# Will this change to a Trainium2 kernel pass its check?

The kernel runs 3 model parts in a row (swinl, vae, smol135) on the 8 cores of one Trainium2 chip. It is written with Tile and Bass and kept as a source tree under src/, which a build step joins into one file. The check builds it, runs it in the instruction-level simulator with the race detector on, and compares the outputs with a reference. The source before the change passes.

## The change

~~~diff
--- a/src/schedule.py
+++ b/src/schedule.py
@@ -19,8 +19,8 @@
     small = [*consts.loads(k, 1), *swinl_loads.rows(k), *vae_loads.rows(k)]
     k.sp.wait_ge(k.sem("prep"), 1)
     for i, one in enumerate(swinl_loads.mlp(k)):
-        stream.issue(k, [one, *small[6 * i : 6 * i + 6]])
-    stream.issue(k, vae_loads.all_of(k))
+        stream.issue(k, [one, *small[7 * i : 7 * i + 7]])
+    stream.issue(k, [*vae_loads.first(k), *swinl_loads.down(k), *vae_loads.second(k)])
     stream.issue(k, smol_loads.cache(k, "k"))
     stream.issue(k, smol_loads.attention(k, (k.sem("gn2.in"), 16)))
     stream.issue(k, smol_loads.cache(k, "v", (k.sem("x2r.in"), 16)))
@@ -39,7 +39,8 @@
     hand.pads(k)
     consts.turn(k, 1, B_VECS)
     consts.keep(k, 1, B_VECS)
-    wo.last(k)
+    query.turn_weights(k)
+    wo.group(k, 2)
     ln2.statistics(k)
     ln2.turn(k)
     up.run(k)
@@ -72,16 +73,23 @@
     conv.second(k)
     conv.residual(k)
     prep.rotation(k)
-    query.turn_weights(k)
-    prep.turn_keys(k, (0, 1, 6, 7), 0, (k.sem("x2.dve"), 8))
+    free = (k.sem("x2.dve"), 8)
+    for chunk, bank in enumerate((0, 1, 6, 7)):
+        prep.turn_keys(k, chunk, bank, free)
+    prep.turn_keys(k, 4, 0, (k.sem("keys.act"), 1))
     query.rows_of_x2(k)
     query.norm(k)
     query.project(k)
-    attend.run(k)
+    attend.scores(k)
+    prep.turn_keys(k, 5, 4)
+    prep.turn_keys(k, 6, 5)
+    attend.mix(k)
     vout.run(k)
     vout.send(k, stage1)
 def smol135(k):
     smol_qkv.tokens(k)
+    prep.turn_keys(k, 7, 0)
+    prep.turn_keys(k, 8, 1)
     smol_qkv.norm(k)
     smol_qkv.project(k)
     smol_qkv.rotate(k)
@@ -110,7 +118,7 @@
 FIRST_TOO = FIRST_ONLY | {
     f"smol.{n}" for n in ("kc", "vc", "w_qk", "w_v", "w_o", "w_gu", "w_dn", "onesf", "maskL", "maskR", "own", "sel", "rot", "xo", "q2", "p")
 }
-SECOND_TOO = {"vae.y1", "vae.identf", "ident", "vecs", "mhalf"}
+SECOND_TOO = {"smol.kc", "vae.y1", "vae.identf", "ident", "vecs", "mhalf"}
 def run(tc, ins, outs):
     k = Ctx(tc, ins, outs)
     stage0 = tc.nc.dram_tensor("y0_stage", [1280, 768], BF)
--- a/src/smol135/prep.py
+++ b/src/smol135/prep.py
@@ -1,4 +1,3 @@
-from src.common import pe
 from src.common.consts import vec
 from src.common.dt import ALU
 from src.common.stream import landed
@@ -52,24 +51,19 @@
     for half in (0, 1):
         cols, other = slice(32 * half, 32 * half + 32), slice(32 - 32 * half, 64 - 32 * half)
         k.dve.scalar_tensor_tensor(rot[:, cols], i2[:, other], cosin[:, 1:2], rot[:, cols], ALU.mult, ALU.add).then_inc(s, 1)
-def turn_keys(k, banks, warm, *waits):
+def turn_keys(k, chunk, bank, *waits):
     kc = k.t["smol.kc"].rearrange("p q (i two) e -> p (q i) (two e)", two=2)
-    k.pe.wait_ge(*landed(k, c.L_K))
-    for wait in waits:
+    lo, hi = 8 * chunk, min(8 * chunk + 8, c.BLOCKS)
+    for wait in (landed(k, c.L_K), *waits):
         k.pe.wait_ge(*wait)
-    for chunk in range(9):
-        lo, hi, bank = 8 * chunk, min(8 * chunk + 8, c.BLOCKS), banks[chunk % 4]
-        if chunk >= 4:
-            k.pe.wait_ge(k.sem("keys.dve" if chunk % 2 else "keys.act"), chunk // 2 - 1)
-        pe.warm(k, k.bank[bank], warm)
-        for i in range(lo, hi):
-            last = k.pe.transpose(k.bank16[bank][:, 128 * (i - lo) : 128 * (i - lo + 1)], kc[:, i], k.t["ident"])
-        last.then_inc(k.sem("keys.pe"), 1)
-        out, src = kc[:, lo:hi].rearrange("p i s -> p (i s)"), k.bank16[bank][:, : 128 * (hi - lo)]
-        if chunk % 2:
-            k.dve.wait_ge(k.sem("keys.pe"), chunk + 1)
-            k.dve.tensor_copy(out, src).then_inc(k.sem("keys.dve"), 1)
-        else:
-            k.act.wait_ge(k.sem("keys.pe"), chunk + 1)
-            k.act.copy(out, src).then_inc(k.sem("keys.act"), 1)
+    for i in range(lo, hi):
+        last = k.pe.transpose(k.bank16[bank][:, 128 * (i - lo) : 128 * (i - lo + 1)], kc[:, i], k.t["ident"])
+    last.then_inc(k.sem("keys.pe"), 1)
+    out, src = kc[:, lo:hi].rearrange("p i s -> p (i s)"), k.bank16[bank][:, : 128 * (hi - lo)]
+    if chunk % 2:
+        k.dve.wait_ge(k.sem("keys.pe"), chunk + 1)
+        k.dve.tensor_copy(out, src).then_inc(k.sem("keys.dve"), 1)
+    else:
+        k.act.wait_ge(k.sem("keys.pe"), chunk + 1)
+        k.act.copy(out, src).then_inc(k.sem("keys.act"), 1)
 
--- a/src/smol135/qkv.py
+++ b/src/smol135/qkv.py
@@ -62,6 +62,8 @@
     k.pe.wait_ge(k.sem("smol.rot"), 6)
     k.pe.wait_ge(k.sem("tiles.act"), v.MVT + 2)
     k.pe.wait_ge(k.sem("tiles.dve"), v.MVT + 2)
+    k.pe.wait_ge(k.sem("keys.act"), 5)
+    k.pe.wait_ge(k.sem("keys.dve"), 4)
     for odd in (0, 1):
         rows = slice(64 * odd, 64 * odd + 64)
         heads = t["smol.qkT"][rows].rearrange("p m b -> p (m b)")
--- a/src/swinl/attn.py
+++ b/src/swinl/attn.py
@@ -96,6 +96,7 @@
                 wo.early(k, q - PAIRS + 3)
     wo.early(k, 3)
     mix(k, 2)
+    wo.group(k, 1)
 def dve_program(k):
     nmx, total, rin = k.t["swinl.nmx"], k.t["swinl.sum"], k.t["swinl.rin"]
     for s in range(c.TILES + LAG + 4):
--- a/src/swinl/ln2.py
+++ b/src/swinl/ln2.py
@@ -25,7 +25,7 @@
         k.dve.wait_ge(kept, 2 * part + 2)
         k.dve.wait_ge(power, 2 * part + 2)
         norms.normalize(k, xn[:n, part], x1[:n, part], mv[:n, part, 0:1], rs[:n, part, 0:1]).then_inc(normed, 1)
-    k.pe.wait_ge(k.sem("attn.copy_act"), 6)
+    k.pe.wait_ge(k.sem("kT.act"), 4)
     k.pe.wait_ge(k.sem("vecs"), 4)
     k.pe.wait_ge(k.sem("attn.mixed"), 3)
     for part, n in enumerate(c.PART):
--- a/src/swinl/loads.py
+++ b/src/swinl/loads.py
@@ -29,12 +29,15 @@
     return [*projection(k, c.L_Q, "w_q"), *projection(k, c.L_K, "w_k"), first, *projection(k, c.L_V, "w_v"), *later]
 def mlp(k):
     t, ins = k.t, k.ins
-    up, down = ktiles(ins["swinl_w_up"][:, :]), ktiles(ins["swinl_w_down"][:, :])
+    up, cols = ktiles(ins["swinl_w_up"][:, :]), lambda i: slice(1024 * i, 1024 * (i + 1))
     return [
         (c.L_O, t["swinl.w_o"], ktiles(ins["swinl_w_o"][:, :])),
-        *[(c.L_UP[i], t["swinl.w_up"][:, :, 1024 * i : 1024 * (i + 1)], up[:, :, 1024 * i : 1024 * (i + 1)]) for i in range(3)],
-        *[(c.L_DOWN[i], t["swinl.w_down"][:, 12 * i : 12 * (i + 1)], down[:, 12 * i : 12 * (i + 1)]) for i in range(2)],
+        *[(c.L_UP[i], t["swinl.w_up"][:, :, cols(i)], up[:, :, cols(i)]) for i in range(3)],
     ]
+def down(k):
+    w, rows = ktiles(k.ins["swinl_w_down"][:, :]), lambda i: slice(12 * i, 12 * (i + 1))
+    wait = (k.sem("mixx.in2"), 12)
+    return [(c.L_DOWN[i], k.t["swinl.w_down"][:, rows(i)], w[:, rows(i)], wait) for i in range(2)]
 def first_norm(k):
     return [(c.L_GB, k.t["swinl.gb"][:, i], k.ins[f"swinl_{n}"][:].rearrange("(p k) -> p k", k=c.KT)) for i, n in enumerate(("g_a", "b_a"))]
 def value_bias(k):
--- a/src/swinl/wo.py
+++ b/src/swinl/wo.py
@@ -19,14 +19,15 @@
         k.pe.wait_ge(k.sem("prep"), 5)
         k.pe.wait_ge(*landed(k, c.L_O))
         k.pe.wait_ge(k.sem("attn.mixed"), 2)
-        for g in (0, 1):
-            k.pe.wait_ge(k.sem(f"mixx.in{g}"), COUNT)
+        k.pe.wait_ge(k.sem("mixx.in0"), COUNT)
     k.pe.wait_ge(k.sem("attn.exp"), FREE[at])
     add = (t["swinl.addA"], t["swinl.addB"])[part]
-    pairs = [(add[: n + 1], t["swinl.xr"][: n + 1, part, lo:hi]), *heads(k, part, half, 0), *heads(k, part, half, 1)]
+    pairs = [(add[: n + 1], t["swinl.xr"][: n + 1, part, lo:hi]), *heads(k, part, half, 0)]
     pe.group(k, bank(k, part, half), pairs, stop=False)
-def last(k):
-    k.pe.wait_ge(k.sem("mixx.in2"), COUNT)
+def group(k, g):
+    k.pe.wait_ge(k.sem(f"mixx.in{g}"), COUNT)
     for part, half in HALVES:
-        pe.group(k, bank(k, part, half), heads(k, part, half, 2), start=False).then_inc(k.sem("wo.pe"), 1)
+        last = pe.group(k, bank(k, part, half), heads(k, part, half, g), start=False, stop=g == 2)
+        if g == 2:
+            last.then_inc(k.sem("wo.pe"), 1)
 
--- a/src/vae/attend.py
+++ b/src/vae/attend.py
@@ -1,13 +1,9 @@
-from src.common import pe
 from src.common.dt import ACT, ALU, AX
 from src.vae import config as c
 HALF = 4 * c.OWN
-def run(k):
-    t = k.t
-    qk, x2T, p, pT, rows = (t[f"vae.{n}"] for n in ("qkT", "x2T", "p", "pT", "x2rows"))
-    mx, sm, mix = t["vae.mx"], t["vae.sm"], t["vae.mix"]
+def scores(k):
+    qk, x2T = k.t["vae.qkT"], k.t["vae.x2T"]
     keys = x2T.rearrange("p r (k n) -> p r k n", k=c.KT)
-    s = k.sem("vattn.dve")
     k.pe.wait_ge(k.sem("x2T.in"), 16)
     k.pe.wait_ge(k.sem("tiles.dve"), c.QT + 2)
     k.pe.wait_ge(k.sem("tiles.act"), c.QT + 2)
@@ -20,7 +16,10 @@
             )
             if ci == c.KT - 1:
                 last.then_inc(k.sem("vattn.scores"), 1)
-    pe.warm(k, k.bank[c.B_MIX[1]], 5)
+def mix(k):
+    t = k.t
+    p, pT, rows, mx, sm, mix = (t[f"vae.{n}"] for n in ("p", "pT", "x2rows", "mx", "sm", "mix"))
+    s = k.sem("vattn.dve")
     for half in (0, 1):
         k.dve.wait_ge(k.sem("vattn.scores"), half + 1)
         k.dve.tensor_reduce(mx[: c.Q, half : half + 1], k.bank[c.B_S[half]][: c.Q, :HALF], AX.X, ALU.max).then_inc(s, 1)
@@ -50,6 +49,8 @@
     k.dve.wait_ge(k.sem("vattn.turned"), 2)
     k.dve.tensor_copy(flat[: c.OWN, 4 * c.Q :], k.bank16[c.B_PT[1]][: c.OWN, : 4 * c.Q]).then_inc(k.sem("vattn.pT_dve"), 1)
     k.pe.wait_ge(k.sem("x2r.in"), 16)
+    k.pe.wait_ge(k.sem("keys.act"), 4)
+    k.pe.wait_ge(k.sem("keys.dve"), 3)
     for r in range(8):
         k.pe.wait_ge(k.sem("vattn.pT" if r < 4 else "vattn.pT_dve"), 1)
         for half in (0, 1):
--- a/src/vae/config.py
+++ b/src/vae/config.py
@@ -10,7 +10,7 @@
 L_ROWS = (15, 80)
 B_HAND, B_GROUP = 0, 1
 B_C1, B_C2 = (2, 3, 4, 5), (0, 1, 6, 7)
-B_KT = (2, 5)
+B_KT = (1, 4)
 B_RES = (2, 3)
 B_GROUP3 = 4
 B_Q, B_QK = (0, 1, 6, 7), (4, 5, 0, 1)
--- a/src/vae/loads.py
+++ b/src/vae/loads.py
@@ -4,13 +4,16 @@
     return ap.rearrange("(k p) m -> p k m", p=128)
 def taps(ap):
     return ap.rearrange("j (k p) m -> p (j k) m", p=128)
-def all_of(k):
-    t, ins = k.t, k.ins
-    old = lambda slot: (ring(k, slot), 16)
+def first(k):
+    t, ins, old = k.t, k.ins, lambda slot: (ring(k, slot), 16)
     return [
-        (c.L_K, t["vae.w_k"], ktiles(ins["vae_w_k"][:, :]), old(1), (k.sem("mixx.in2"), 12)),
         (c.L_C1, t["vae.w_c1"], taps(ins["vae_w_c1"][:, :, :]), old(0)),
+        (c.L_K, t["vae.w_k"], ktiles(ins["vae_w_k"][:, :]), old(1), (k.sem("mixx.in0"), 12)),
         (c.L_Q, t["vae.w_q"], ktiles(ins["vae_w_q"][:, :]), old(2)),
+    ]
+def second(k):
+    t, ins, old = k.t, k.ins, lambda slot: (ring(k, slot), 16)
+    return [
         (c.L_C2, t["vae.w_c2"], taps(ins["vae_w_c2"][:, :, :]), old(3), (k.sem("qkv.pe"), 9)),
         (c.L_V, t["vae.w_v"], ktiles(ins["vae_w_v"][:, :]), old(4), (k.sem("wo.pe"), 4)),
         (c.L_O, t["vae.w_o"], ktiles(ins["vae_w_o"][:, :]), old(5)),
--- a/src/vae/plan.py
+++ b/src/vae/plan.py
@@ -7,7 +7,7 @@
         96768,
         ("vae.w_c1", [12, 512], BF, "start", "conv1"),
         ("vae.w_q", [4, 512], BF, "start", "query"),
-        ("vae.w_k", [4, 512], BF, "start", "gather"),
+        ("vae.w_k", [4, 512], BF, "start", "wo"),
         ("vae.w_kT", [4, 512], BF, "start", "query"),
     ),
     *stack(
--- a/src/vae/query.py
+++ b/src/vae/query.py
@@ -6,15 +6,17 @@
 def turn_weights(k):
     w, wT = k.t["vae.w_k"], k.t["vae.w_kT"]
     k.pe.wait_ge(*landed(k, c.L_K))
+    k.pe.wait_ge(k.sem("attn.exp"), 30)
+    k.pe.wait_ge(k.sem("attn.copy_act"), 6)
     for co in range(c.KT):
         bank = k.bank16[c.B_KT[co % 2]]
         if co >= 2:
-            k.pe.wait_ge(k.sem("kT.dve"), co - 1)
+            k.pe.wait_ge(k.sem("kT.act"), co - 1)
         for ci in range(c.KT):
             last = k.pe.transpose(bank[:, 128 * ci : 128 * (ci + 1)], w[:, ci, 128 * co : 128 * (co + 1)], k.t["ident"])
         last.then_inc(k.sem("kT.pe"), 1)
-        k.dve.wait_ge(k.sem("kT.pe"), co + 1)
-        k.dve.tensor_copy(wT[:, co], bank[:, :512]).then_inc(k.sem("kT.dve"), 1)
+        k.act.wait_ge(k.sem("kT.pe"), co + 1)
+        k.act.copy(wT[:, co], bank[:, :512]).then_inc(k.sem("kT.act"), 1)
 def rows_of_x2(k):
     t = k.t
     x2q, identf = t["vae.x2q"], t["vae.identf"]
@@ -55,8 +57,8 @@
             k.dve.tensor_scalar(hq[:, kt], t["vae.x2q"][:, kt], a[:, kt : kt + 1], d[:, kt : kt + 1], ALU.mult, ALU.add).then_inc(on_dve, 1)
     k.pe.wait_ge(*landed(k, c.L_Q))
     k.pe.wait_ge(k.sem("x2.dve"), 8)
-    k.pe.wait_ge(k.sem("keys.act"), 5)
-    k.pe.wait_ge(k.sem("keys.dve"), 4)
+    k.pe.wait_ge(k.sem("keys.act"), 3)
+    k.pe.wait_ge(k.sem("keys.dve"), 2)
     by_input(k, t["vae.w_q"], hq, c.B_Q, c.HQ)
     for co in range(c.KT):
         src = k.bank[c.B_Q[co]][:, : c.Q]
@@ -66,7 +68,7 @@
         else:
             k.dve.wait_ge(on_pe, co + 1)
             k.dve.tensor_scalar(qT[:, co], src, vec(k, "vae_b_q", co), None, ALU.add).then_inc(on_dve, 1)
-    k.pe.wait_ge(k.sem("kT.dve"), 4)
+    k.pe.wait_ge(k.sem("kT.act"), 4)
     k.pe.wait_ge(on_dve, c.QT + 1)
     k.pe.wait_ge(on_act, c.QT + 1)
     by_input(k, t["vae.w_kT"], qT, c.B_QK, c.QT)
~~~

## Review

The change reorders key transposes and weight loads in src/schedule.py. This read asks what order lines 1 to 80 of src/schedule.py set before the change.

~~~text
$ cat -n src/schedule.py | sed -n '1,80p'
1	from concourse import mybir
2	from src.common import consts, exchange, stream
3	from src.common.ctx import Ctx
4	from src.common.dt import BF
5	from src.smol135 import ffn, mix, prep, scores
6	from src.smol135 import loads as smol_loads
7	from src.smol135 import qkv as smol_qkv
8	from src.swinl import attn, down, ln1, ln2, mixx, out, qkv, up, wo
9	from src.swinl import loads as swinl_loads
10	from src.swinl.config import B_VECS
11	from src.vae import attend, conv, hand, query, vout
12	from src.vae import loads as vae_loads
13	def load(k):
14	    stream.issue(k, [*swinl_loads.first_norm(k), *consts.loads(k, 0), *swinl_loads.value_bias(k)], k.act)
15	    swinl_loads.inputs(k)
16	    stream.issue(k, swinl_loads.attention(k))
17	    swinl_loads.own_rows(k)
18	    consts.clear(k)
19	    small = [*consts.loads(k, 1), *swinl_loads.rows(k), *vae_loads.rows(k)]
20	    k.sp.wait_ge(k.sem("prep"), 1)
21	    for i, one in enumerate(swinl_loads.mlp(k)):
22	        stream.issue(k, [one, *small[6 * i : 6 * i + 6]])
23	    stream.issue(k, vae_loads.all_of(k))
24	    stream.issue(k, smol_loads.cache(k, "k"))
25	    stream.issue(k, smol_loads.attention(k, (k.sem("gn2.in"), 16)))
26	    stream.issue(k, smol_loads.cache(k, "v", (k.sem("x2r.in"), 16)))
27	    stream.issue(k, smol_loads.mlp(k))
28	def swinl(k):
29	    consts.make(k)
30	    consts.turn(k, 0, 7)
31	    qkv.prepare(k)
32	    ln1.run(k)
33	    hand.prepare(k)
34	    prep.constants(k)
35	    consts.residual_tiles(k)
36	    qkv.first(k)
37	    attn.run(k)
38	    mixx.send(k, "attn.mixed")
39	    hand.pads(k)
40	    consts.turn(k, 1, B_VECS)
41	    consts.keep(k, 1, B_VECS)
42	    wo.last(k)
43	    ln2.statistics(k)
44	    ln2.turn(k)
45	    up.run(k)
46	    k.act.preload_act_table_set(conv.ROOT)
47	    down.matmuls(k, 0, 0, 0, 24)
48	    down.evacuate(k, 0, 0)
49	def vae(k, stage0, stage1):
50	    down.matmuls(k, 0, 1, 0, 4)
51	    hand.transposes(k)
52	    hand.keep(k)
53	    down.matmuls(k, 0, 1, 4, 16)
54	    hand.send(k)
55	    down.matmuls(k, 0, 1, 16, 24)
56	    down.evacuate(k, 0, 1)
57	    down.matmuls(k, 1, 0, 0, 10)
58	    conv.first_norm(k)
59	    hand.edges(k)
60	    out.send(k, stage0, 0)
61	    down.matmuls(k, 1, 0, 10, 12)
62	    conv.first(k)
63	    conv.statistics(k)
64	    down.matmuls(k, 1, 0, 12, 15)
65	    conv.exchange_stats(k)
66	    down.matmuls(k, 1, 0, 15, 24)
67	    down.evacuate(k, 1, 0)
68	    down.matmuls(k, 1, 1, 0, 24)
69	    conv.second_norm(k)
70	    down.evacuate(k, 1, 1)
71	    out.send(k, stage0, 1)
72	    conv.second(k)
73	    conv.residual(k)
74	    prep.rotation(k)
75	    query.turn_weights(k)
76	    prep.turn_keys(k, (0, 1, 6, 7), 0, (k.sem("x2.dve"), 8))
77	    query.rows_of_x2(k)
78	    query.norm(k)
79	    query.project(k)
80	    attend.run(k)
~~~

The read showed the order: in swinl the old wo.last at line 42 stood after consts.keep, and query.turn_weights stood at line 75. The next question is which waits for attn.exp and attn.copy_act stand in the first half of src/swinl/attn.py.

~~~text
$ cat -n src/swinl/attn.py | sed -n '1,80p'
1	from src.common import pe
2	from src.common.dt import ACT, ALU, AX
3	from src.common.stream import landed
4	from src.swinl import config as c
5	from src.swinl import qkv, wo
6	LAG = 6
7	RING_S, RING_P, RING_T = 4, 10, 2
8	PAIRS = c.TILES // 2
9	ON_ACT = (1, 3)
10	LATER = {2: ("q", 1), 4: ("k", 1), 6: ("q", 2), 8: ("k", 2)}
11	def copies(q, on_act):
12	    mine = [p for p in range(5) if (p in ON_ACT) == on_act]
13	    return len(mine) * (q // 5) + sum(p <= q % 5 for p in mine)
14	def run(k):
15	    pe_program(k)
16	    dve_program(k)
17	    act_program(k)
18	def scores(k, i):
19	    g, b = divmod(i, c.BLOCKS)
20	    t, out = k.t, k.bank[c.B_S[i % RING_S]][:, : c.WIN]
21	    if i >= RING_S:
22	        k.pe.wait_ge(k.sem("attn.exp"), i - RING_S + 1)
23	    if b == 0:
24	        k.pe.wait_ge(*landed(k, c.L_BIAS[(0, 2, 2)[g]]))
25	        k.pe.wait_ge(k.sem("qkv.dve"), (1, 5, 6)[g])
26	        k.pe.wait_ge(k.sem("qkv.act"), (2, 4, 6)[g])
27	    if i == 3:
28	        k.pe.wait_ge(k.sem("qkv.dve"), 4)
29	    pe.warm(k, k.bank[c.B_S[i % RING_S]][:, c.WIN :])
30	    bias, first = t["swinl.bias"][:, g], 288 - 32 * b
31	    if i % 2:
32	        k.pe.matmul(out[:, :64], t["flip"], bias[:, first + 256 : first + 320], start=True, stop=False, skip_group_check=True)
33	        k.pe.matmul(out[:, 64:], t["flip"], bias[:, first : first + 256], start=False, stop=False, skip_group_check=True)
34	    else:
35	        k.pe.matmul(out, t["flip"], bias[:, first : first + 320], start=True, stop=False, skip_group_check=True)
36	    keys = t["swinl.kT"][:, g, :320] if i % 2 else t["swinl.kT"][:, g, 64:]
37	    k.pe.matmul(out, t["swinl.qbd"][:, g, b], keys, start=False, stop=True, skip_group_check=True).then_inc(k.sem("attn.scores"), 1)
38	def turn(k, q):
39	    bank, p = k.bank16[c.B_PT[q % RING_T]], k.t["swinl.p"].rearrange("p (q two) r -> p q (two r)", two=2)
40	    if q >= RING_T:
41	        k.pe.wait_ge(k.sem("attn.copy_act" if (q - RING_T) % 5 in ON_ACT else "attn.copy_dve"), copies(q - RING_T, (q - RING_T) % 5 in ON_ACT))
42	    k.pe.wait_ge(k.sem("attn.scaled"), 2 * q + 2)
43	    for piece in range(5):
44	        cols = slice(128 * piece, 128 * (piece + 1))
45	        last = k.pe.transpose(bank[:, cols], p[:, q % (RING_P // 2), cols], k.t["ident"])
46	    last.then_inc(k.sem("attn.turned"), 1)
47	def mix(k, g):
48	    v, pT, bank = k.t["swinl.v"], k.t["swinl.pT"][:, g % 2], k.bank[c.B_MIX[g % 2]]
49	    k.pe.wait_ge(k.sem("attn.copy_act"), copies(5 * g + 4, True))
50	    k.pe.wait_ge(k.sem("attn.copy_dve"), copies(5 * g + 4, False))
51	    if g == 0:
52	        k.pe.wait_ge(k.sem("qkv.act"), 6)
53	        k.pe.wait_ge(k.sem("qkv.dve"), 6)
54	    if g == 2:
55	        k.pe.wait_ge(k.sem("attn.mixed"), 1)
56	    for step in range(4):
57	        if step == 3:
58	            k.pe.wait_ge(k.sem("attn.half"), g + 1)
59	        for j in range(4):
60	            head = slice(128 * g + 32 * j, 128 * g + 32 * j + 32)
61	            out = bank[32 * j : 32 * j + 32, : c.WIN]
62	            if step in (0, 2):
63	                chunk = step // 2
64	                rhs = pT.rearrange("p q (x u) -> p q x u", u=32)[:, :, 4 * chunk + j : 4 * chunk + j + 13 : 12]
65	                lhsT = v[:, chunk, head]
66	                out = out.rearrange("p (q o u) -> p q o u", q=5, o=2)
67	            else:
68	                odd = step // 2
69	                rows = slice(64 * odd, 64 * odd + 64)
70	                rhs = pT[rows, :, 256 + 32 * j : 288 + 32 * j]
71	                lhsT = v[rows, 2, head]
72	                out = out.rearrange("p (q o u) -> p q o u", q=5, o=2)[:, :, odd]
73	            last = k.pe.matmul(out, lhsT, rhs, start=step == 0, stop=step == 3)
74	        if step == 1:
75	            last.then_inc(k.sem("attn.half"), 1)
76	    last.then_inc(k.sem("attn.mix"), 1)
77	def pe_program(k):
78	    k.pe.wait_ge(k.sem("consts"), 3)
79	    for s in range(c.TILES + LAG + 2):
80	        if s in LATER:
~~~

This read asks how the PE, DVE and ACT programs end, and where the counts attn.exp 30 and attn.copy_act 6 come from.

~~~text
$ cat -n src/swinl/attn.py | sed -n '80,156p'
80	        if s in LATER:
81	            kind, g = LATER[s]
82	            (qkv.q_matmuls if kind == "q" else qkv.k_matmuls)(k, g)
83	        if s < c.TILES:
84	            scores(k, s)
85	        if s == 0:
86	            qkv.v_matmuls(k, 0)
87	        if s == 1:
88	            qkv.v_matmuls(k, 1)
89	            qkv.v_matmuls(k, 2)
90	        if s >= LAG and (s - LAG) % 2 and (s - LAG) // 2 < PAIRS:
91	            q = (s - LAG) // 2
92	            turn(k, q)
93	            if q % 5 == 0 and q:
94	                mix(k, q // 5 - 1)
95	            if q > PAIRS - 4:
96	                wo.early(k, q - PAIRS + 3)
97	    wo.early(k, 3)
98	    mix(k, 2)
99	def dve_program(k):
100	    nmx, total, rin = k.t["swinl.nmx"], k.t["swinl.sum"], k.t["swinl.rin"]
101	    for s in range(c.TILES + LAG + 4):
102	        if s < c.TILES:
103	            k.dve.wait_ge(k.sem("attn.scores"), s + 1)
104	            k.dve.tensor_reduce(nmx[:, s : s + 1], k.bank[c.B_S[s % RING_S]][:, : c.WIN], AX.X, ALU.max, negate=True).then_inc(k.sem("attn.max"), 1)
105	        if s < 2:
106	            for i in ((0,), (1, 2))[s]:
107	                qkv.v_evacuate(k, i)
108	        if s in LATER and LATER[s][0] == "q":
109	            qkv.q_evacuate(k, LATER[s][1], k.dve, 4 + 2 * LATER[s][1])
110	        if s % 2 == 0 and 4 <= s <= c.TILES + 2:
111	            q = s // 2 - 2
112	            k.dve.wait_ge(k.sem("attn.exp"), 2 * q + 2)
113	            k.dve.reciprocal(rin[:, 2 * q : 2 * q + 2], total[:, 2 * q : 2 * q + 2]).then_inc(k.sem("attn.rin"), 1)
114	        if s % 2 and 5 <= s <= c.TILES + 3:
115	            q = (s - 5) // 2
116	            k.dve.wait_ge(k.sem("attn.rin"), q + 1)
117	            for i in (2 * q, 2 * q + 1):
118	                tile = k.t["swinl.p"][:, i % RING_P]
119	                k.dve.tensor_scalar(tile, tile, rin[:, i : i + 1], None, ALU.mult).then_inc(k.sem("attn.scaled"), 1)
120	        q = (s - LAG - 2) // 2
121	        if s % 2 == 0 and 0 <= q < PAIRS and q % 5 not in ON_ACT:
122	            copy(k, q, k.dve)
123	def copy(k, q, engine):
124	    engine.wait_ge(k.sem("attn.turned"), q + 1)
125	    if q >= 10:
126	        engine.wait_ge(k.sem("attn.mix"), 1)
127	    out, in_ = k.t["swinl.pT"][:, q // 5 % 2, q % 5], k.bank16[c.B_PT[q % RING_T]][:, :640]
128	    if engine is k.act:
129	        k.act.copy(out, in_).then_inc(k.sem("attn.copy_act"), 1)
130	    else:
131	        k.dve.tensor_copy(out, in_).then_inc(k.sem("attn.copy_dve"), 1)
132	def act_program(k):
133	    p, nmx, total = k.t["swinl.p"], k.t["swinl.nmx"], k.t["swinl.sum"]
134	    for s in range(c.TILES + LAG + 4):
135	        if s < c.TILES:
136	            k.act.wait_ge(k.sem("attn.max"), s + 1)
137	            if s >= RING_P:
138	                k.act.wait_ge(k.sem("attn.turned"), (s - RING_P) // 2 + 1)
139	            k.act.activation(
140	                p[:, s % RING_P], k.bank[c.B_S[s % RING_S]][:, : c.WIN], ACT.Exp, bias=nmx[:, s : s + 1], accum_out=total[:, s : s + 1],
141	            ).then_inc(k.sem("attn.exp"), 1)
142	        if s in LATER:
143	            kind, g = LATER[s]
144	            if kind == "q":
145	                qkv.q_evacuate(k, g, k.act, 4 + 2 * g)
146	            else:
147	                qkv.k_evacuate(k, g, 5 + 2 * g)
148	        q = (s - LAG - 2) // 2
149	        if s % 2 == 0 and 0 <= q < PAIRS and q % 5 in ON_ACT:
150	            copy(k, q, k.act)
151	        if s % 2 == 0 and q in (6, 11):
152	            mix_copy(k, q // 5 - 1)
153	    mix_copy(k, 2)
154	def mix_copy(k, g):
155	    k.act.wait_ge(k.sem("attn.mix"), g + 1)
156	    k.act.copy(k.t["swinl.mixT"][:, g], k.bank[c.B_MIX[g % 2]][:, : c.WIN]).then_inc(k.sem("attn.mixed"), 1)
~~~

This read asks which banks and constants src/swinl/config.py names, in particular those of attention, wo and ln2.

~~~text
$ cat -n src/swinl/config.py | sed -n '1,25p'
1	WIN, DIM, HID = 320, 768, 3072
2	KT = DIM // 128
3	HALF = DIM // 2
4	GROUPS, BLOCKS = 3, 10
5	TILES = GROUPS * BLOCKS
6	SCALE, EPS = 0.176776695, 1e-5
7	PART = (96, 64)
8	COLS = (0, 96, 160)
9	HT = HID // 128
10	ROWS = (128, 128, 64)
11	SPAN = 608
12	L_X = ((0, 16), (1, 16), (2, 16))
13	L_Q, L_K, L_V, L_XR, L_O = (3, 16), (4, 16), (5, 16), (7, 64), (8, 16)
14	L_BIAS = ((6, 16), (16, 16), (16, 32))
15	L_UP, L_DOWN = ((9, 16), (10, 16), (11, 16)), ((12, 16), (13, 16))
16	L_BV, L_ROWS = (15, 16), (15, 80)
17	L_GB = (17, 32)
18	B_Q, B_K, B_V = 6, 7, (3, 4, 5)
19	B_S, B_PT, B_MIX = (0, 1, 2, 5), (3, 4), (6, 7)
20	B_WO = ((7, 2), (5, 0))
21	B_VECS = 3
22	B_LN2 = ((4, 3), (6, 1))
23	B_UP = (7, 2, 5, 0)
24	B_DOWN = ((4, 5), (6, 7))
25	CUTS = ((0, 512), (512, 768))
~~~

The lines of src/swinl/attn.py and src/swinl/config.py give bank 1 to score tile 29, freed by attn.exp 30, and bank 4 to pair 13, copied on ACT as the sixth copy_act. This read asks which slot and count each load of vae has in src/vae/config.py, and which banks B_S, B_PT, B_MIX, B_GROUP and B_KT name.

~~~text
$ cat -n src/vae/config.py | sed -n '1,20p'
1	POS, CH = 768, 512
2	KT = CH // 128
3	OWN, HALO = 96, 2
4	WIDE = OWN + 2 * HALO
5	MID = OWN + 2
6	SHARED = 16
7	Q = OWN + SHARED
8	EPS, SCALE = 1e-6, 0.044194174
9	L_C1, L_K, L_Q, L_C2, L_V, L_O = (0, 32), (1, 32), (2, 32), (3, 32), (4, 32), (5, 32)
10	L_ROWS = (15, 80)
11	B_HAND, B_GROUP = 0, 1
12	B_C1, B_C2 = (2, 3, 4, 5), (0, 1, 6, 7)
13	B_KT = (2, 5)
14	B_RES = (2, 3)
15	B_GROUP3 = 4
16	B_Q, B_QK = (0, 1, 6, 7), (4, 5, 0, 1)
17	B_S, B_PT, B_MIX, B_MT, B_V = (6, 7), (0, 1), (4, 5), (6, 7), (0, 1, 4, 5)
18	HQ, QT, QKT, MIXT, MVT = 0, 2, 4, 6, 8
19	EDGES = 8
20	TAIL = 32
~~~

This read asks which banks and waits src/vae/query.py uses in rows_of_x2, norm and project, around the key transposes.

~~~text
$ cat -n src/vae/query.py | sed -n '1,80p'
1	from src.common import exchange, groupnorm, pe
2	from src.common.consts import vec
3	from src.common.dt import ACT, ALU, BF
4	from src.common.stream import landed
5	from src.vae import config as c
6	def turn_weights(k):
7	    w, wT = k.t["vae.w_k"], k.t["vae.w_kT"]
8	    k.pe.wait_ge(*landed(k, c.L_K))
9	    for co in range(c.KT):
10	        bank = k.bank16[c.B_KT[co % 2]]
11	        if co >= 2:
12	            k.pe.wait_ge(k.sem("kT.dve"), co - 1)
13	        for ci in range(c.KT):
14	            last = k.pe.transpose(bank[:, 128 * ci : 128 * (ci + 1)], w[:, ci, 128 * co : 128 * (co + 1)], k.t["ident"])
15	        last.then_inc(k.sem("kT.pe"), 1)
16	        k.dve.wait_ge(k.sem("kT.pe"), co + 1)
17	        k.dve.tensor_copy(wT[:, co], bank[:, :512]).then_inc(k.sem("kT.dve"), 1)
18	def rows_of_x2(k):
19	    t = k.t
20	    x2q, identf = t["vae.x2q"], t["vae.identf"]
21	    shared = t["vae.tails"][:, 7].bitcast(BF).rearrange("p (k n) -> p k n", k=c.KT)
22	    k.dve.wait_ge(k.sem("tail.in"), 16)
23	    k.dve.tensor_copy(x2q[:, :, c.OWN :], shared).then_inc(k.sem("x2.shared"), 1)
24	    k.pe.wait_ge(k.sem("x2.shared"), 1)
25	    k.pe.wait_ge(k.sem("x2.dve"), 7)
26	    k.pe.wait_ge(k.sem("conv2.act"), 4)
27	    k.pe.wait_ge(*landed(k, c.L_ROWS))
28	    for half in (0, 1):
29	        bank = k.bank[c.B_RES[half]][: c.Q, :256]
30	        for kt in (2 * half, 2 * half + 1):
31	            cols = slice(128 * (kt % 2), 128 * (kt % 2) + 128)
32	            last = k.pe.matmul(bank[:, cols], x2q[:, kt], identf, start=kt % 2 == 0, stop=False, skip_group_check=True)
33	        last.then_inc(k.sem("x2r.pe"), 1)
34	    pe.warm(k, k.bank[c.B_QK[1]], 3)
35	    for half in (0, 1):
36	        k.act.wait_ge(k.sem("x2r.pe"), half + 1)
37	        k.act.copy(t["vae.x2r"][:, 256 * half : 256 * half + 256][: c.OWN], k.bank[c.B_RES[half]][: c.OWN, :256]).then_inc(k.sem("x2r.act"), 1)
38	    k.pool.wait_ge(k.sem("x2r.act"), 2)
39	    exchange.gather(k, t["vae.x2rows"][: c.OWN], t["vae.x2r"][: c.OWN], k.sem("x2r.in"), k.sem("sent"))
40	def norm(k):
41	    groupnorm.affine(k, 2, "gn3", vec(k, "vae_g_at", 0, 4), vec(k, "vae_b_at", 0, 4), k.bank[c.B_GROUP3], c.EPS)
42	    pe.warm(k, k.bank[c.B_QK[1]], 4)
43	def project(k):
44	    t = k.t
45	    on_dve, on_act, on_pe = k.sem("tiles.dve"), k.sem("tiles.act"), k.sem("tiles.pe")
46	    a, d = t["vae.a"][:, 2], t["vae.d"][:, 2]
47	    hq, qT, qk = t["vae.hq"], t["vae.qT"], t["vae.qkT"]
48	    k.dve.wait_ge(k.sem("gn3"), groupnorm.DONE)
49	    k.act.wait_ge(k.sem("gn3"), groupnorm.DONE)
50	    k.act.wait_ge(k.sem("x2.shared"), 1)
51	    for kt in range(c.KT):
52	        if kt % 2:
53	            k.act.activation(hq[:, kt], t["vae.x2q"][:, kt], ACT.Identity, bias=d[:, kt : kt + 1], scale=a[:, kt : kt + 1]).then_inc(on_act, 1)
54	        else:
55	            k.dve.tensor_scalar(hq[:, kt], t["vae.x2q"][:, kt], a[:, kt : kt + 1], d[:, kt : kt + 1], ALU.mult, ALU.add).then_inc(on_dve, 1)
56	    k.pe.wait_ge(*landed(k, c.L_Q))
57	    k.pe.wait_ge(k.sem("x2.dve"), 8)
58	    k.pe.wait_ge(k.sem("keys.act"), 5)
59	    k.pe.wait_ge(k.sem("keys.dve"), 4)
60	    by_input(k, t["vae.w_q"], hq, c.B_Q, c.HQ)
61	    for co in range(c.KT):
62	        src = k.bank[c.B_Q[co]][:, : c.Q]
63	        if co % 2:
64	            k.act.wait_ge(on_pe, co + 1)
65	            k.act.activation(qT[:, co], src, ACT.Identity, bias=vec(k, "vae_b_q", co)).then_inc(on_act, 1)
66	        else:
67	            k.dve.wait_ge(on_pe, co + 1)
68	            k.dve.tensor_scalar(qT[:, co], src, vec(k, "vae_b_q", co), None, ALU.add).then_inc(on_dve, 1)
69	    k.pe.wait_ge(k.sem("kT.dve"), 4)
70	    k.pe.wait_ge(on_dve, c.QT + 1)
71	    k.pe.wait_ge(on_act, c.QT + 1)
72	    by_input(k, t["vae.w_kT"], qT, c.B_QK, c.QT)
73	    for ci in range(c.KT):
74	        src = k.bank[c.B_QK[ci]][:, : c.Q]
75	        if ci % 2:
76	            k.act.wait_ge(on_pe, 4 + ci + 1)
77	            k.act.mul(qk[:, ci], src, a[:, ci : ci + 1]).then_inc(on_act, 1)
78	        else:
79	            k.dve.wait_ge(on_pe, 4 + ci + 1)
80	            k.dve.tensor_scalar(qk[:, ci], src, a[:, ci : ci + 1], None, ALU.mult).then_inc(on_dve, 1)
~~~

This read asks which banks src/vae/attend.py uses for scores, turned probabilities and mix, and where a write to banks 4 and 5 comes before the new key waits.

~~~text
$ cat -n src/vae/attend.py | sed -n '1,66p'
1	from src.common import pe
2	from src.common.dt import ACT, ALU, AX
3	from src.vae import config as c
4	HALF = 4 * c.OWN
5	def run(k):
6	    t = k.t
7	    qk, x2T, p, pT, rows = (t[f"vae.{n}"] for n in ("qkT", "x2T", "p", "pT", "x2rows"))
8	    mx, sm, mix = t["vae.mx"], t["vae.sm"], t["vae.mix"]
9	    keys = x2T.rearrange("p r (k n) -> p r k n", k=c.KT)
10	    s = k.sem("vattn.dve")
11	    k.pe.wait_ge(k.sem("x2T.in"), 16)
12	    k.pe.wait_ge(k.sem("tiles.dve"), c.QT + 2)
13	    k.pe.wait_ge(k.sem("tiles.act"), c.QT + 2)
14	    for ci in range(c.KT):
15	        k.pe.wait_ge(k.sem("tiles.act" if ci % 2 else "tiles.dve"), c.QKT + ci // 2 + 1)
16	        for half in (0, 1):
17	            last = k.pe.matmul(
18	                k.bank[c.B_S[half]][: c.Q, :HALF], qk[:, ci], keys[:, 4 * half : 4 * half + 4, ci],
19	                start=ci == 0, stop=ci == c.KT - 1,
20	            )
21	            if ci == c.KT - 1:
22	                last.then_inc(k.sem("vattn.scores"), 1)
23	    pe.warm(k, k.bank[c.B_MIX[1]], 5)
24	    for half in (0, 1):
25	        k.dve.wait_ge(k.sem("vattn.scores"), half + 1)
26	        k.dve.tensor_reduce(mx[: c.Q, half : half + 1], k.bank[c.B_S[half]][: c.Q, :HALF], AX.X, ALU.max).then_inc(s, 1)
27	    k.dve.wait_ge(s, 2)
28	    k.dve.tensor_scalar(mx[: c.Q, 2:3], mx[: c.Q, 0:1], mx[: c.Q, 1:2], -c.SCALE, ALU.max, ALU.mult).then_inc(s, 1)
29	    k.act.wait_ge(s, 3)
30	    for half in (0, 1):
31	        k.act.activation(
32	            p[: c.Q, HALF * half : HALF * (half + 1)], k.bank[c.B_S[half]][: c.Q, :HALF], ACT.Exp,
33	            bias=mx[: c.Q, 2:3], scale=c.SCALE, accum_out=sm[: c.Q, half : half + 1],
34	        ).then_inc(k.sem("vattn.exp"), 1)
35	    k.dve.wait_ge(k.sem("vattn.exp"), 2)
36	    k.dve.tensor_tensor(sm[: c.Q, 2:3], sm[: c.Q, 0:1], sm[: c.Q, 1:2], ALU.add).then_inc(s, 1)
37	    k.dve.wait_ge(s, 4)
38	    k.dve.reciprocal(sm[: c.Q, 3:4], sm[: c.Q, 2:3]).then_inc(s, 1)
39	    k.pe.wait_ge(k.sem("tiles.dve"), c.QKT + 2)
40	    k.pe.wait_ge(k.sem("tiles.act"), c.QKT + 2)
41	    for r in range(8):
42	        k.pe.wait_ge(k.sem("vattn.exp"), r // 4 + 1)
43	        out = k.bank16[c.B_PT[r // 4]][: c.OWN, c.Q * (r % 4) : c.Q * (r % 4 + 1)]
44	        last = k.pe.transpose(out, p[: c.Q, c.OWN * r : c.OWN * (r + 1)], k.t["ident"][: c.Q, : c.Q])
45	        if r % 4 == 3:
46	            last.then_inc(k.sem("vattn.turned"), 1)
47	    flat = pT.rearrange("p r q -> p (r q)")
48	    k.act.wait_ge(k.sem("vattn.turned"), 1)
49	    k.act.copy(flat[: c.OWN, : 4 * c.Q], k.bank16[c.B_PT[0]][: c.OWN, : 4 * c.Q]).then_inc(k.sem("vattn.pT"), 1)
50	    k.dve.wait_ge(k.sem("vattn.turned"), 2)
51	    k.dve.tensor_copy(flat[: c.OWN, 4 * c.Q :], k.bank16[c.B_PT[1]][: c.OWN, : 4 * c.Q]).then_inc(k.sem("vattn.pT_dve"), 1)
52	    k.pe.wait_ge(k.sem("x2r.in"), 16)
53	    for r in range(8):
54	        k.pe.wait_ge(k.sem("vattn.pT" if r < 4 else "vattn.pT_dve"), 1)
55	        for half in (0, 1):
56	            last = k.pe.matmul(
57	                k.bank[c.B_MIX[half]][: c.Q, :256], pT[: c.OWN, r], rows[: c.OWN, r, 256 * half : 256 * half + 256], start=r == 0, stop=r == 7,
58	            )
59	            if r == 7:
60	                last.then_inc(k.sem("vattn.mix"), 1)
61	    k.act.wait_ge(s, 5)
62	    k.act.wait_ge(k.sem("vattn.mix"), 1)
63	    k.act.mul(mix[: c.Q, :256], k.bank[c.B_MIX[0]][: c.Q, :256], sm[: c.Q, 3:4]).then_inc(k.sem("vattn.out"), 1)
64	    k.dve.wait_ge(s, 5)
65	    k.dve.wait_ge(k.sem("vattn.mix"), 2)
66	    k.dve.tensor_scalar(mix[: c.Q, 256:], k.bank[c.B_MIX[1]][: c.Q, :256], sm[: c.Q, 3:4], None, ALU.mult).then_inc(k.sem("vattn.out_dve"), 1)
~~~

The diff gives keys 5 and 6 the banks 4 and 5 and adds waits for keys.act 4 and keys.dve 3 to attend's mix, ahead of its matmuls into these banks; the listing before the change holds no key wait. Open hazard: chunks 7 and 8 use banks 0 and 1 in smol135. This read asks what smol135/qkv.py does with banks and waits around them.

~~~text
$ cat -n src/smol135/qkv.py | sed -n '1,80p'
1	from src.common import exchange
2	from src.common.consts import vec
3	from src.common.dt import ALU, AX
4	from src.common.stream import landed
5	from src.smol135 import config as c
6	from src.vae import config as v
7	def tokens(k):
8	    t, s = k.t, k.sem("sqkv.dve")
9	    xo = t["smol.xo"]
10	    rows = slice(96, 112)
11	    bank = k.bank16[c.B_X][:, : 4 * c.TOK].rearrange("p (k n) -> p k n", k=4)
12	    k.pe.wait_ge(k.sem("vattn.out"), 1)
13	    for kt in range(4):
14	        last = k.pe.transpose(bank[:, kt], t["vae.y1"][rows, 128 * kt : 128 * (kt + 1)], t["ident"][rows, rows])
15	    last.then_inc(k.sem("sqkv.x"), 1)
16	    k.dve.wait_ge(k.sem("sqkv.x"), 1)
17	    for _, rank in exchange.arms(k.dve):
18	        own = slice(c.OWN * rank, c.OWN * (rank + 1))
19	        k.dve.tensor_copy(xo[:, :4], bank[:, :, own]).then_inc(s, 1)
20	        k.dve.tensor_copy(xo[:64, 4], bank[:64, 0, own]).then_inc(s, 1)
21	def norm(k):
22	    t, s = k.t, k.sem("sqkv.dve")
23	    xo = t["smol.xo"]
24	    k.dve.wait_ge(s, 2)
25	    gain = vec(k, "smol135_g_a", 0, 5).unsqueeze(2).to_broadcast([128, 5, c.OWN])
26	    k.dve.tensor_tensor(t["smol.xg"], xo, gain, ALU.mult).then_inc(s, 1)
27	    k.dve.tensor_tensor(t["smol.sq"], xo, xo, ALU.mult).then_inc(s, 1)
28	    k.dve.wait_ge(s, 4)
29	    k.dve.tensor_reduce(t["smol.ss"], t["smol.sq"].rearrange("p k n -> p n k"), AX.X, ALU.add).then_inc(s, 1)
30	    bank = k.bank16[c.B_X][:, : 4 * c.TOK].rearrange("p (k n) -> p k n", k=4)
31	    k.dve.tensor_copy(t["smol.x3T"][:, :4], bank).then_inc(s, 1)
32	    k.dve.tensor_copy(t["smol.x3T"][:64, 4], bank[:64, 0]).then_inc(s, 1)
33	    k.pe.wait_ge(s, 5)
34	    k.pe.wait_ge(k.sem("smol.consts"), 7)
35	    k.pe.matmul(k.bank[c.B_MS][:, : c.OWN], t["smol.onesf"], t["smol.ss"], start=True, stop=True).then_inc(k.sem("sqkv.ms"), 1)
36	    rsqrt(k, t["smol.rs"], k.bank[c.B_MS][:, : c.OWN], "sqkv.ms", "sqkv.mean", "sqkv.rs")
37	def rsqrt(k, out, sums, ready, mean, done):
38	    k.dve.wait_ge(k.sem(ready), 1)
39	    k.dve.tensor_scalar(out, sums, 1.0 / c.DIM, c.EPS, ALU.mult, ALU.add).then_inc(k.sem(mean), 1)
40	    k.pool.wait_ge(k.sem(mean), 1)
41	    half = k.t["mhalf"][: out.shape[0], : out.shape[1]]
42	    k.pool.tensor_tensor(out, out, half, ALU.pow).then_inc(k.sem(done), 1)
43	def project(k):
44	    t, s = k.t, k.sem("sqkv.dve")
45	    w, xg, xn = t["smol.w_qk"], t["smol.xg"], t["smol.xn"]
46	    bank = k.bank[c.B_QK][:, : 6 * c.OWN].rearrange("p (m n) -> p m n", n=c.OWN)
47	    k.pe.wait_ge(*landed(k, c.L_QK))
48	    k.pe.wait_ge(s, 3)
49	    k.pe.wait_ge(k.sem("tiles.dve"), v.MIXT + 2)
50	    for m in range(6):
51	        for kt, n in enumerate(c.KT):
52	            last = k.pe.matmul(bank[:, m], w[:n, kt, 128 * m : 128 * (m + 1)], xg[:n, kt], start=m == kt == 0, stop=kt == 4, skip_group_check=True)
53	    last.then_inc(k.sem("sqkv.qk"), 1)
54	    rs = t["smol.rs"].unsqueeze(1)
55	    k.dve.wait_ge(k.sem("sqkv.rs"), 1)
56	    k.dve.tensor_tensor(xn, xg, rs.to_broadcast([128, 5, c.OWN]), ALU.mult).then_inc(s, 1)
57	    k.dve.wait_ge(k.sem("sqkv.qk"), 1)
58	    k.dve.tensor_tensor(t["smol.qkT"], bank, rs.to_broadcast([128, 6, c.OWN]), ALU.mult).then_inc(s, 1)
59	def rotate(k):
60	    t = k.t
61	    k.pe.wait_ge(k.sem("sqkv.dve"), 9)
62	    k.pe.wait_ge(k.sem("smol.rot"), 6)
63	    k.pe.wait_ge(k.sem("tiles.act"), v.MVT + 2)
64	    k.pe.wait_ge(k.sem("tiles.dve"), v.MVT + 2)
65	    for odd in (0, 1):
66	        rows = slice(64 * odd, 64 * odd + 64)
67	        heads = t["smol.qkT"][rows].rearrange("p m b -> p (m b)")
68	        for half in (0, 1):
69	            last = k.pe.matmul(k.bank[c.B_ROT[odd]][64 * half : 64 * half + 64, :12], t["smol.rot"][rows], heads, start=True, stop=True)
70	        last.then_inc(k.sem("sqkv.turned"), 1)
71	    for half in (0, 1):
72	        rows = slice(64 * half, 64 * half + 64)
73	        heads = t["smol.q2"][rows, half].rearrange("p b (m two) -> p m b two", two=2)
74	        src = [k.bank[c.B_ROT[odd]][rows, :12].rearrange("p (m b) -> p m b", b=c.OWN) for odd in (0, 1)]
75	        k.dve.wait_ge(k.sem("sqkv.turned"), 1)
76	        k.dve.tensor_copy(heads[:, :, :, 0], src[0]).then_inc(k.sem("sqkv.q2"), 1)
77	        k.act.wait_ge(k.sem("sqkv.turned"), 2)
78	        k.act.copy(heads[:, :, :, 1], src[1]).then_inc(k.sem("sqkv.q2_act"), 1)
79	def values(k):
80	    t = k.t
~~~

src/smol135/qkv.py showed tokens waiting on vattn.out 1, project on tiles.dve MIXT+2, and tiles MVT+2 waited only in rotate, after the new chunks 7 and 8. This read asks when src/vae/vout.py's readers of banks 0 and 1 finish in PE order.

~~~text
$ cat -n src/vae/vout.py | sed -n '1,63p'
1	from src.common import exchange
2	from src.common.consts import vec
3	from src.common.dt import ACT, ALU
4	from src.common.stream import landed
5	from src.vae import config as c
6	from src.vae.query import by_input
7	def run(k):
8	    t = k.t
9	    a, d = t["vae.a"][:, 2], t["vae.d"][:, 2]
10	    mix, mixT, mv, y1 = (t[f"vae.{n}"] for n in ("mix", "mixT", "mvT", "y1"))
11	    for kt in (0, 2, 1, 3):
12	        if kt < 2:
13	            k.pe.wait_ge(k.sem("vattn.exp"), 2)
14	        k.pe.wait_ge(k.sem("vattn.out" if kt < 2 else "vattn.out_dve"), 1)
15	        bank = k.bank16[c.B_MT[kt % 2]][:, 128 * (kt // 2) : 128 * (kt // 2) + c.Q]
16	        k.pe.transpose(bank, mix[: c.Q, 128 * kt : 128 * (kt + 1)], k.t["ident"][: c.Q, : c.Q]).then_inc(k.sem("vout.turned"), 1)
17	    for kt in range(c.KT):
18	        src = k.bank16[c.B_MT[kt % 2]][:, 128 * (kt // 2) : 128 * (kt // 2) + c.Q]
19	        if kt % 2:
20	            k.act.wait_ge(k.sem("vout.turned"), 4)
21	            k.act.activation(mixT[:, kt], src, ACT.Identity, bias=d[:, kt : kt + 1], scale=a[:, kt : kt + 1]).then_inc(k.sem("tiles.act"), 1)
22	        else:
23	            k.dve.wait_ge(k.sem("vout.turned"), 2)
24	            k.dve.tensor_scalar(mixT[:, kt], src, a[:, kt : kt + 1], d[:, kt : kt + 1], ALU.mult, ALU.add).then_inc(k.sem("tiles.dve"), 1)
25	    k.pe.wait_ge(*landed(k, c.L_V))
26	    by_input(k, t["vae.w_v"], mixT, c.B_V, c.MIXT)
27	    for co in range(c.KT):
28	        src = k.bank[c.B_V[co]][:, : c.Q]
29	        if co % 2:
30	            k.act.wait_ge(k.sem("tiles.pe"), 8 + co + 1)
31	            k.act.activation(mv[:, co], src, ACT.Identity, bias=vec(k, "vae_b_v", co)).then_inc(k.sem("tiles.act"), 1)
32	        else:
33	            k.dve.wait_ge(k.sem("tiles.pe"), 8 + co + 1)
34	            k.dve.tensor_scalar(mv[:, co], src, vec(k, "vae_b_v", co), None, ALU.add).then_inc(k.sem("tiles.dve"), 1)
35	    k.pe.wait_ge(*landed(k, c.L_O))
36	    k.pe.wait_ge(k.sem("x2r.act"), 2)
37	    for half in (0, 1):
38	        cols = slice(256 * half, 256 * half + 256)
39	        k.pe.matmul(k.bank[c.B_RES[half]][: c.Q, :256], t["ones"][0:1, : c.Q], t["vae.row_o"][0:1, cols], start=False, stop=False, skip_group_check=True)
40	    for co in range(c.KT):
41	        k.pe.wait_ge(k.sem("tiles.act" if co % 2 else "tiles.dve"), c.MVT + co // 2 + 1)
42	        for half in (0, 1):
43	            cols = slice(256 * half, 256 * half + 256)
44	            out = k.bank[c.B_RES[half]][: c.Q, :256]
45	            last = k.pe.matmul(out, mv[:, co], t["vae.w_o"][:, co, cols], start=False, stop=co == c.KT - 1, skip_group_check=True)
46	            if co == c.KT - 1:
47	                last.then_inc(k.sem("vout.pe"), 1)
48	    k.act.wait_ge(k.sem("vout.pe"), 1)
49	    k.act.copy(y1[: c.Q, :256], k.bank[c.B_RES[0]][: c.Q, :256]).then_inc(k.sem("vout.y1_act"), 1)
50	    k.dve.wait_ge(k.sem("vout.pe"), 2)
51	    k.dve.tensor_copy(y1[: c.Q, 256:], k.bank[c.B_RES[1]][: c.Q, :256]).then_inc(k.sem("vout.y1_dve"), 1)
52	def send(k, stage):
53	    for arm, rank in exchange.arms(k.pool):
54	        engines = exchange.take(list(range(16)), rank, 0, 8)
55	        rows = stage[c.OWN * rank : c.OWN * (rank + 1), :]
56	        move = exchange.transfer(arm, 0, engines, [(rows, k.t["vae.y1"][: c.OWN])], k.sem("y1.in"))
57	        k.pool.wait_ge(k.sem("vout.y1_act"), 1)
58	        k.pool.wait_ge(k.sem("vout.y1_dve"), 1)
59	        exchange.send_all(k, [move], k.sem("sent"))
60	def arrived(k):
61	    for _, rank in exchange.arms(k.sp):
62	        if rank == 0:
63	            k.sp.wait_ge(k.sem("y1.in"), 8 * 8)
~~~

Lines 40-41 of src/vae/vout.py make PE wait for MVT+1 and MVT+2 of both engines before the section ends. This read asks which banks B_X, B_MS, B_QK and B_ROT src/smol135/config.py names.

~~~text
$ cat -n src/smol135/config.py | sed -n '1,15p'
1	TOK, OWN, DIM, HD = 16, 2, 576, 64
2	HEADS, KV = 9, 3
3	KT = (128, 128, 128, 128, 64)
4	PAST, NT = 2816, 22
5	ROWS = OWN * HEADS
6	COLS = (NT + 1) * ROWS
7	EPS, SCALE = 1e-6, 0.125
8	HID = 96
9	FAR = 2.0 ** 100
10	BLOCKS = 66
11	L_K, L_V, L_QK, L_WV, L_O, L_GU, L_DN = (6, 32), (7, 80), (8, 80), (9, 48), (10, 48), (11, 80), (12, 32)
12	B_X, B_MS, B_QK, B_ROT, B_S = 4, 5, 6, (0, 1), 7
13	B_MX, B_MB, B_MIX, B_SUM, B_NEW = 4, 5, 2, 3, 6
14	B_MT, B_O, B_MS2, B_GU, B_DN, B_OUT = 0, 1, 4, 5, (6, 7), (2, 3)
15	HALF = DIM // 2
~~~

The configuration gave B_X 4, B_MS 5 and B_QK 6, so chunks 7 and 8 in banks 0 and 1 stay apart from these three; B_ROT (0, 1) comes after rotate's new key waits, and B_MT and B_O name banks 0 and 1 too. This read asks what COUNT in src/swinl/mixx.py is and whether groups 0, 1 and 2 reach the same count.

~~~text
$ cat -n src/swinl/mixx.py | sed -n '1,31p'
1	from src.common import exchange
2	from src.swinl import config as c
3	COUNT = 12
4	def pieces(window, to):
5	    out = []
6	    for part, first, n in ((0, 96 * to, 96), (1, 768 + 64 * to, 64)):
7	        lo, hi = max(first, c.WIN * window), min(first + n, c.WIN * (window + 1))
8	        if lo < hi:
9	            out.append((lo - c.WIN * window, hi - lo, c.COLS[part] + lo - first))
10	    return out
11	def engines_for(rank, to):
12	    windows = [w for w in range(4) if pieces(w, to)]
13	    if len(windows) == 3:
14	        return 2
15	    near = [exchange.die(2 * w) == exchange.die(to) for w in windows]
16	    mine = windows.index(rank // 2)
17	    return (4, 2)[mine] if near[0] == near[1] else (4 if near[mine] else 2)
18	def send(k, after):
19	    src, dst = k.t["swinl.mixT"], k.t["swinl.mixall"]
20	    for arm, rank in exchange.arms(k.pool):
21	        window, hh = divmod(rank, 2)
22	        for g in range(c.GROUPS):
23	            free, moves = list(range(16)), []
24	            for to in sorted((to for to in range(8) if pieces(window, to)), key=lambda to: exchange.die(to) == exchange.die(rank)):
25	                got = exchange.take(free, rank, to, engines_for(rank, to))
26	                parts = [(dst[:, 3 * hh + g, col : col + n], src[:, g, row : row + n]) for row, n, col in pieces(window, to)]
27	                moves.append(exchange.transfer(arm, to, got, parts, k.sem(f"mixx.in{g}")))
28	            k.pool.wait_ge(k.sem(after), g + 1)
29	            exchange.send_all(k, moves, k.sem("sent"))
30	def sent(rank):
31	    return c.GROUPS * sum(engines_for(rank, to) for to in range(8) if pieces(rank // 2, to))
~~~

The lines of src/swinl/mixx.py gave COUNT 12 at line 3 and one transfer per destination in each group, with engine counts that do not depend on the group, so the waits at 12 hold for all three. This read asks what src/swinl/ln2.py waits on before PE writes banks 4, 3, 6 and 1, and whether the new kT.act wait covers those the change drops.

~~~text
$ cat -n src/swinl/ln2.py | sed -n '1,46p'
1	from src.common import norms
2	from src.common.consts import vec
3	from src.common.dt import ACT, ALU
4	from src.swinl import config as c
5	def statistics(k):
6	    t = k.t
7	    x1, st, mv, rs = (t[f"swinl.{n}"] for n in ("x1", "st2", "mv2", "rs2"))
8	    stats, kept, power = k.sem("ln2.stats"), k.sem("ln2.kept"), k.sem("ln2.power")
9	    for part, n in enumerate(c.PART):
10	        for half, (lo, hi) in enumerate(c.CUTS):
11	            bank = k.bank[c.B_WO[part][half]][:n, : hi - lo]
12	            k.dve.wait_ge(k.sem("wo.pe"), 2 * part + half + 1)
13	            norms.row_stats(k, st[:n, part, half : half + 1], None, [bank], stats)
14	            k.act.wait_ge(stats, 3 * part + half + 1)
15	            k.act.copy(x1[:n, part, lo:hi], bank).then_inc(kept, 1)
16	        k.dve.wait_ge(stats, 3 * part + 2)
17	        k.dve.bn_aggr(mv[:n, part], st[:n, part]).then_inc(stats, 1)
18	        k.act.wait_ge(stats, 3 * part + 3)
19	        norms.rstd(k, rs[:n, part, 0:1], mv[:n, part, 1:2], t["eps"][:n], power, 2 * part + 2)
20	def turn(k):
21	    t = k.t
22	    x1, xn, h2T, mv, rs = (t[f"swinl.{n}"] for n in ("x1", "xn2", "h2T", "mv2", "rs2"))
23	    kept, power, normed, turned = (k.sem(f"ln2.{n}") for n in ("kept", "power", "normed", "turned"))
24	    for part, n in enumerate(c.PART):
25	        k.dve.wait_ge(kept, 2 * part + 2)
26	        k.dve.wait_ge(power, 2 * part + 2)
27	        norms.normalize(k, xn[:n, part], x1[:n, part], mv[:n, part, 0:1], rs[:n, part, 0:1]).then_inc(normed, 1)
28	    k.pe.wait_ge(k.sem("attn.copy_act"), 6)
29	    k.pe.wait_ge(k.sem("vecs"), 4)
30	    k.pe.wait_ge(k.sem("attn.mixed"), 3)
31	    for part, n in enumerate(c.PART):
32	        k.pe.wait_ge(normed, part + 1)
33	        for kt in (0, 2, 4, 1, 3, 5):
34	            bank = k.bank16[c.B_LN2[part][kt % 2]][:, 128 * (kt // 2) : 128 * (kt // 2) + n]
35	            k.pe.transpose(bank, xn[:n, part, 128 * kt : 128 * (kt + 1)], t["ident"][:n, :n]).then_inc(turned, 1)
36	    for part, n in enumerate(c.PART):
37	        cols = slice(c.COLS[part], c.COLS[part + 1])
38	        for kt in range(c.KT):
39	            src = k.bank16[c.B_LN2[part][kt % 2]][:, 128 * (kt // 2) : 128 * (kt // 2) + n]
40	            gain, bias = vec(k, "swinl_g_m", kt), vec(k, "swinl_b_m", kt)
41	            if kt % 2 == 0:
42	                k.act.wait_ge(turned, 6 * part + 3)
43	                k.act.activation(h2T[:, kt, cols], src, ACT.Identity, bias=bias, scale=gain).then_inc(k.sem("ln2.act"), 1)
44	            else:
45	                k.dve.wait_ge(turned, 6 * part + 6)
46	                k.dve.tensor_scalar(h2T[:, kt, cols], src, gain, bias, ALU.mult, ALU.add).then_inc(k.sem("ln2.dve"), 1)
~~~

src/swinl/ln2.py writes banks 4, 3, 6 and 1 after its waits, and kT.act 4 covers the new users of banks 1 and 4. hand.pads and by_input were not read. What does the check say of the changed kernel?

## Verdict

1. The change moves w_k transposes into banks 1 and 4 before wo group 2, splits key transposes over two sections, and loads w_down later.
2. Banks 1 and 4: attn.exp 30 frees score tile 29; copy_act 6 frees pair 13. ln2 then waits for kT.act 4, the last copy from these banks.
3. Group 1 follows mix 2, and wo banks 7, 2, 5 and 0 stay apart from mix bank 6, vector bank 3 and banks 1 and 4. mixx gives each group the same count.
4. Queue: w_k waits for mixx.in0, ahead of the mixx.in2 wait of w_down, so PE gets w_k before it needs group 2.
5. Keys 0 to 4 are covered by keys.act 3 and keys.dve 2 before B_Q. Keys 5 and 6 use banks 4 and 5 after scores has waited for the qk readers; mix waits for act 4 and dve 3 before writing there.
6. The heaviest risk is keys 7 and 8 in banks 0 and 1. vout lines 40-41 made PE wait for both engines' MVT+2. B_X, B_MS and B_QK are 4, 5 and 6; rotate (banks 0 and 1) waits for act 5 and dve 4, ahead of the scores.
7. hand.pads and by_input were not read; those are unchanged, and likely harmless.

Forecast: passes.

## The check

~~~text
tile_stack_swinl_vae_smol135.py: 42 modules, 1972 lines
Relative error of output 0 in the simulator: 4.072e-03
Relative error of output 1 in the simulator: 4.733e-03
Relative error of output 2 in the simulator: 5.831e-03
1 passed
~~~

## What the pass rests on

The check passed with all three outputs compared. The candidate to take away is the keys.act 5 wait in rotate, for bank 1 and the last chunk. This grep asks which other waits of src/smol135/qkv.py could order the ACT copy of chunk 8 before the PE matmuls of rotate.

~~~text
$ grep -rnE 'pe\.wait_ge|act\.wait_ge|dve\.wait_ge' src/smol135/qkv.py
12:    k.pe.wait_ge(k.sem("vattn.out"), 1)
16:    k.dve.wait_ge(k.sem("sqkv.x"), 1)
24:    k.dve.wait_ge(s, 2)
28:    k.dve.wait_ge(s, 4)
33:    k.pe.wait_ge(s, 5)
34:    k.pe.wait_ge(k.sem("smol.consts"), 7)
38:    k.dve.wait_ge(k.sem(ready), 1)
47:    k.pe.wait_ge(*landed(k, c.L_QK))
48:    k.pe.wait_ge(s, 3)
49:    k.pe.wait_ge(k.sem("tiles.dve"), v.MIXT + 2)
55:    k.dve.wait_ge(k.sem("sqkv.rs"), 1)
57:    k.dve.wait_ge(k.sem("sqkv.qk"), 1)
61:    k.pe.wait_ge(k.sem("sqkv.dve"), 9)
62:    k.pe.wait_ge(k.sem("smol.rot"), 6)
63:    k.pe.wait_ge(k.sem("tiles.act"), v.MVT + 2)
64:    k.pe.wait_ge(k.sem("tiles.dve"), v.MVT + 2)
65:    k.pe.wait_ge(k.sem("keys.act"), 5)
66:    k.pe.wait_ge(k.sem("keys.dve"), 4)
77:        k.dve.wait_ge(k.sem("sqkv.turned"), 1)
79:        k.act.wait_ge(k.sem("sqkv.turned"), 2)
84:    k.pe.wait_ge(k.sem("sqkv.dve"), 9)
85:    k.pe.wait_ge(*landed(k, c.L_WV))
89:    k.act.wait_ge(k.sem("sqkv.v"), 1)
~~~

This read asks whether src/smol135/scores.py waits on anything from ACT after rotate, which decides what else loses its order besides bank 1.

~~~text
$ cat -n src/smol135/scores.py | sed -n '1,25p'
1	from src.common.dt import ACT, ALU, AX
2	from src.smol135 import config as c
3	from src.vae import config as v
4	def matmuls(k):
5	    t = k.t
6	    kc = t["smol.kc"].rearrange("p q (i two) e -> p q i (two e)", two=2)
7	    q2, bank = t["smol.q2"], k.bank[c.B_S][:, : c.COLS]
8	    tiles = bank.rearrange("p (n b h) -> p n b h", b=c.OWN, h=c.HEADS)
9	    k.pe.wait_ge(k.sem("tiles.act"), v.MIXT + 2)
10	    k.pe.wait_ge(k.sem("keys.act"), 5)
11	    k.pe.wait_ge(k.sem("keys.dve"), 4)
12	    k.pe.matmul(bank[:, c.NT * c.ROWS :], t["smol.maskL"][0:3], t["smol.maskR"][0:3], start=True, stop=False, skip_group_check=True)
13	    k.pe.wait_ge(k.sem("sqkv.q2"), 2)
14	    k.pe.wait_ge(k.sem("sqkv.q2_act"), 2)
15	    for j in range(c.KV):
16	        heads = slice(3 * j, 3 * j + 3)
17	        k.pe.matmul(
18	            tiles[: c.OWN, c.NT, :, heads], q2[:64, 0, :, c.HEADS + j], q2[:64, 0, :, heads], start=False, stop=False, skip_group_check=True,
19	        )
20	    for i in range(c.NT // 2):
21	        for b in range(c.OWN):
22	            for j in range(c.KV):
23	                heads = slice(3 * j, 3 * j + 3)
24	                last = k.pe.matmul(
25	                    tiles[:, 2 * i : 2 * i + 2, b, heads], kc[:, c.KV * b + j, i], q2[:, :, b, heads],
~~~

scores.py lines 9-14 wait on keys.act 5, keys.dve 4 and ACT's q2_act after rotate, so the chunk reads stay ordered. In qkv.py the PE waits up to line 66 show no other link to ACT's copy of chunk 8. Does taking away line 65 leave bank 1 unordered?

The wait of PE for keys.act 5 in rotate guards PSUM bank 1. Chunk 8 of the keys is transposed into bank 1, and ACT copies it out as its fifth increment of keys.act. The rotate matmuls then write bank 1, the second bank of B_ROT. The other waits inside rotate come from DVE, or from ACT work issued before that copy. Without this wait nothing that was read orders ACT's read of bank 1 before PE's write, so the race detector should refuse the pair.

~~~diff
--- a/src/smol135/qkv.py
+++ b/src/smol135/qkv.py
@@ -62,7 +62,6 @@
     k.pe.wait_ge(k.sem("smol.rot"), 6)
     k.pe.wait_ge(k.sem("tiles.act"), v.MVT + 2)
     k.pe.wait_ge(k.sem("tiles.dve"), v.MVT + 2)
-    k.pe.wait_ge(k.sem("keys.act"), 5)
     k.pe.wait_ge(k.sem("keys.dve"), 4)
     for odd in (0, 1):
         rows = slice(64 * odd, 64 * odd + 64)
~~~

Likely a data race: the race detector should raise RaceCondition for PSUM bank 1, between ACT's copy of key chunk 8 and a rotate matmul of PE in src/smol135/qkv.py.

~~~text
tile_stack_swinl_vae_smol135.py: 42 modules, 1971 lines
E   concourse.bass_interp.WorkerRaceCondition: Worker process crashed during simulation: 1 (exit code 1), 2 (exit code 1), 3 (exit code 1), 4 (exit code 1), 5 (exit code 1), 6 (exit code 1), 7 (exit code 1), 8 (exit code 1)
E   Worker 1 raised bass_rust.PsumBankConflict: PSUM bank conflict (core 0): PE WRITE(bank1) and the earlier Activation READ(bank1) both use PSUM bank 1, partitions 0-31, and nothing orders them: the earlier instruction is Activation instruction #148 and engine PE is only synchronized with Activation instructions through #147. Two engines may not access one 2048-byte PSUM bank within the same 32-partition quadrant at the same time, reads included and whether or not their bytes overlap (here partitions 0-127 on Activation and 0-63 on PE): the bank is one single-ported RAM per partition and the hardware does not arbitrate. On trn2 the NEFF runs to completion and NRT reports TRAINIUM_NC_ERROR_TYPE_PSUM_COLLISION (NRT_EXEC_COMPLETED_WITH_ERR, code 1004), a colliding read can return corrupted data and a colliding Activation or DVE write is mostly dropped; measured for every pairing of a PE write, an Activation read or write and a DVE read or write in one block, clean across quadrants and across banks. Order the two with a semaphore wait, or put them on different banks. (neuron-cc's schedu
E   Prior Instruction I-23446 : ACT TensorCopy wait:S[vout_y1_act]>=1 out=[dt.bfloat16@timed_kernel/smol_kc_188_set+8192:[[8448, 128], [1, 256]]] in=[dt.bfloat16@bank1_set:[[1024, 128], [1, 256]]]  update:S[keys_act]++1 layer=timed_kernel
E   Current Instruction I-23505 :  PE Matmult out=[dt.float32@bank1_set:[[512, 64], [1, 12]]] in=[dt.bfloat16@timed_kernel/smol_qkT_203_set+768:[[12, 64], [1, 12]], dt.bfloat16@timed_kernel/smol_rot_230_set+4096:[[64, 64], [1, 64]]] start_tensor_calc=True stop_tensor_calc=True tile_size=(64, 64) tile_position=(64, 0)  layer=timed_kernel
E   Prior READ AP: PhysicalAccessPattern(ap=[[1024, 128], [1, 256]], offset=0, dtype=dt.bfloat16, dynamic_ap_info=None, memref='bank1', memsetref='bank1_set', shape_register=None, bass_ap=None)
E   Current WRITE AP: PhysicalAccessPattern(ap=[[512, 64], [1, 12]], offset=0, dtype=dt.float32, dynamic_ap_info=None, memref='bank1', memsetref='bank1_set', shape_register=None, bass_ap=None)
E   Prior Instruction Traceback:
E     File "test_sim_stack_swinl_vae_smol135.py", line 1161, in test_tile_stack_swinl_vae_smol135
E       _rtest()
E     File "test_sim_stack_swinl_vae_smol135.py", line 867, in test_tile_stack_swinl_vae_smol135
E       _ret = tile_stack_swinl_vae_smol135_kernel(tc, ins, outs)
E     File "src/main.py:16, in tile_stack_swinl_vae_smol135_kernel
E       schedule__run(tc, ins, outs)
E     File "src/schedule.py:135, in schedule__run
E       schedule__smol135(k)
E     File "src/schedule.py:92, in schedule__smol135
E       smol135_prep__turn_keys(k, 8, 1)
E     File "src/smol135/prep.py:68, in smol135_prep__turn_keys
E       k.act.copy(out, src).then_inc(k.sem("keys.act"), 1)
E   Current Instruction Traceback:
E     File "test_sim_stack_swinl_vae_smol135.py", line 1161, in test_tile_stack_swinl_vae_smol135
E       _rtest()
E     File "test_sim_stack_swinl_vae_smol135.py", line 867, in test_tile_stack_swinl_vae_smol135
E       _ret = tile_stack_swinl_vae_smol135_kernel(tc, ins, outs)
E     File "src/main.py:16, in tile_stack_swinl_vae_smol135_kernel
E       schedule__run(tc, ins, outs)
E     File "src/schedule.py:135, in schedule__run
E       schedule__smol135(k)
E     File "src/schedule.py:95, in schedule__smol135
E       smol135_qkv__rotate(k)
E     File "src/smol135/qkv.py:70, in smol135_qkv__rotate
E       last = k.pe.matmul(k.bank[smol135_config__B_ROT[odd]][64 * half : 64 * half + 64, :12], t["smol.rot"][rows], heads, start=True, stop=True)
E   (The other workers' errors are in this exception's `raised`, and on stderr.)
1 failed
~~~

## Why

src/schedule.py now sends key chunk 8 through PSUM bank 1, and in src/smol135/prep.py ACT's copy out is the fifth increment of keys.act. In src/smol135/qkv.py, rotate's PE matmuls then write bank 1 behind the added wait for keys.act 5. With that wait the check passed; without it the run failed on this pair as PsumBankConflict, ACT's copy being instruction 148 and PE synchronized with ACT only through 147. The runs do not isolate the other moves, such as the w_k transposes in banks 1 and 4 or the later w_down loads.

In the source before and in the version that passed, PE wrote again to a bank of transposed keys behind a wait counting the copy out; without rotate's wait for keys.act 5, the run failed.

Read before the verdict: src/schedule.py:1-80, src/swinl/attn.py:1-80, src/swinl/attn.py:80-156, src/swinl/config.py:1-25, src/vae/config.py:1-20, src/vae/query.py:1-80, src/vae/attend.py:1-66, src/smol135/qkv.py:1-80, src/vae/vout.py:1-63, src/smol135/config.py:1-15, src/swinl/mixx.py:1-31, src/swinl/ln2.py:1-46.
